# Will this change to a Trainium2 kernel pass its check?

The kernel runs 3 model parts in a row (pe, gru, lumina) on the 8 cores of one Trainium2 chip. It is written with Tile and Bass and kept as a source tree under src/, which a build step joins into one file. The check builds it, runs it in the instruction-level simulator with the race detector on, and compares the outputs with a reference. The source before the change passes.

## The change

~~~diff
--- a/src/lumina/mlp.py
+++ b/src/lumina/mlp.py
@@ -2,49 +2,51 @@
 from src.lumina import config as c
 AF = mybir.ActivationFunctionType
 ALU = mybir.AluOpType
-DOWN = tuple((u, n) for u in range(2) for n in range(3))
-def hidden(nc, a, t, s, stream, tk, m):
-    if m == 0:
+BLOCKS = range(3)
+def hidden(nc, a, t, s, stream, tk, k, first=0):
+    if k == 0:
         for ticket in tk["lw_gu"]:
             stream.need(nc.tensor, ticket)
+    u, m = k // 4, k % 4
+    s.sg.wait(nc.tensor, k - first - 1)
+    s.hd.wait(nc.tensor, k - first - 1)
     for i, name in enumerate(("lw_gate", "lw_up")):
-        out = a.bank(2 * m + i, 256).rearrange("p (s i) -> p s i", s=8)
+        out = a.bank(2 * (k % 2) + i, 128).rearrange("p (s i) -> p s i", s=8)
         for ch in range(c.K):
-            last = nc.tensor.matmul(out, lhsT=t[name][:, ch, 128 * m : 128 * m + 128], rhs=t["lh2_all"][:, :, ch, :], start=ch == 0, stop=ch == c.K - 1)
+            last = nc.tensor.matmul(out, lhsT=t[name][:, ch, 128 * m : 128 * m + 128], rhs=t["lh2_all"][:, :, ch, 16 * u : 16 * u + 16], start=ch == 0, stop=ch == c.K - 1)
         s.pg.up(last)
-def silu(nc, a, t, s, m):
-    s.pg.wait(nc.scalar, 2 * m + 1)
-    s.sg.up(nc.scalar.activation(t["lsg"][:, m, :], a.bank(2 * m, 256), AF.Silu))
-def multiply(nc, a, t, s, m):
-    s.sg.wait(nc.vector, m + 1)
-    s.pg.wait(nc.vector, 2 * m + 2)
-    cut = lambda x: x.rearrange("p (s n i) -> p s n i", s=8, n=2)
-    out = t["lhid"][:, m, :].rearrange("p (n s i) -> p s n i", n=2, s=8)
-    s.hd.up(nc.vector.tensor_tensor(out=out, in0=cut(a.bank(2 * m + 1, 256)), in1=cut(t["lsg"][:, m, :]), op=ALU.mult))
-def down(nc, a, t, s, stream, tk, i, ms=range(4)):
-    u, n = DOWN[i]
+def part(t, name, k):
+    return t[name][:, k % 4, 128 * (k // 4) : 128 * (k // 4) + 128]
+def silu(nc, a, t, s, k, first=0):
+    s.pg.wait(nc.scalar, 2 * (k - first) + 1)
+    s.sg.up(nc.scalar.activation(part(t, "lsg", k), a.bank(2 * (k % 2), 128), AF.Silu))
+def multiply(nc, a, t, s, k, first=0):
+    s.sg.wait(nc.vector, k - first + 1)
+    s.pg.wait(nc.vector, 2 * (k - first) + 2)
+    s.hd.up(nc.vector.tensor_tensor(out=part(t, "lhid", k), in0=a.bank(2 * (k % 2) + 1, 128), in1=part(t, "lsg", k), op=ALU.mult))
+def down(nc, a, t, s, stream, tk, u, n, ms=range(4)):
     for ticket in tk["lw_down"]:
         stream.need(nc.tensor, ticket)
     for m in ms:
-        s.hd.wait(nc.tensor, m + 1)
-        last = nc.tensor.matmul(a.bank(3 * u + n), lhsT=t["lhid"][:, m, 128 * u : 128 * u + 128], rhs=t["lw_down"][:, m, 512 * n : 512 * n + 512], start=m == 0, stop=m == 3)
+        if u == 0:
+            s.hd.wait(nc.tensor, m + 1)
+        last = nc.tensor.matmul(a.bank(4 + n), lhsT=part(t, "lhid", 4 * u + m), rhs=t["lw_down"][:, m, 512 * n : 512 * n + 512], start=m == 0, stop=m == 3)
     if m == 3:
         s.pd.up(last)
-def store(nc, a, t, s, i):
-    u, n = DOWN[i]
-    eng = nc.vector if i % 2 else nc.scalar
-    s.pd.wait(eng, i + 1)
+def store(nc, a, t, s, u, n):
+    eng = nc.vector if n == 1 else nc.scalar
+    s.pd.wait(eng, n + 1)
     out = t[f"lps{u}"][:, 512 * n : 512 * n + 512]
-    (s.s0, s.s1)[u].up(nc.vector.tensor_copy(out, a.bank(3 * u + n)) if i % 2 else nc.scalar.copy(out, a.bank(3 * u + n)))
-def reduce(nc, a, t, k, s):
-    for u, pick in enumerate((k.pick0, k.pick1)):
-        for g in range(4):
-            last = nc.tensor.matmul(a.bank(0, c.W, rows=slice(32 * g, 32 * g + 32)), lhsT=pick[:, 0:32], rhs=t["lpr"][:, u, c.W * g : c.W * g + c.W], start=u == 0, stop=u == 1, skip_group_check=True)
+    s.sent.up(nc.vector.tensor_copy(out, a.bank(4 + n)) if n == 1 else nc.scalar.copy(out, a.bank(4 + n)))
+def reduce(nc, a, t, k, s, u):
+    pick = (k.pick0, k.pick1)[u]
+    for g in range(4):
+        last = nc.tensor.matmul(a.bank(2 * u, c.W, rows=slice(32 * g, 32 * g + 32)), lhsT=pick[:, 0:32], rhs=t["lpr"][:, u, c.W * g : c.W * g + c.W], start=True, stop=True, skip_group_check=True)
     s.pr.up(last)
-def finish(nc, a, t, s):
+def finish(nc, a, t, s, u):
     v = nc.vector
     s.pr.wait(v, 1)
-    s.yt.up(v.tensor_tensor(out=t["lt32"][:, :], in0=a.bank(0, c.W), in1=t["mod5"][:, :], op=ALU.mult))
+    s.yt.up(v.tensor_tensor(out=t["lt32"][:, :], in0=a.bank(2 * u, c.W), in1=t["mod5"][:, :], op=ALU.mult))
     s.yt.wait(v, 1)
-    s.y.up(v.tensor_tensor(out=t["ly"][:, :], in0=t["lxm"][:, :], in1=t["lt32"][:, :], op=ALU.add))
+    s.y.up(v.tensor_tensor(out=t[f"ly{u}"][:, :], in0=t["lxm"][:, :], in1=t["lt32"][:, :], op=ALU.add))
 
--- a/src/lumina/out.py
+++ b/src/lumina/out.py
@@ -1,10 +1,11 @@
 from src.common import exchange
 from src.lumina import config as c
-def send(tc, t, body):
-    sends = [(t["lout"][:, :, c.W * g : c.W * g + c.W], t["ly"][32 * g : 32 * g + 32, :], "R (n i) f -> S (R i) n f", {"n": 2}) for g in range(4)]
-    exchange.publish(tc, sends, [t["lout"][:, :, :]], None, body)
-def store(nc, t, out, here):
+HALF = c.D // 2
+def send(tc, t, u, body):
+    sends = [(t["lout"][:, u, c.W * g : c.W * g + c.W], t[f"ly{u}"][32 * g + 16 * u : 32 * g + 16 * u + 16, :], "R i f -> S (R i) f", None) for g in range(4)]
+    exchange.publish(tc, sends, [t["lout"][:, u, :]], None, body)
+def store(nc, t, out, u, here):
     rows = out.rearrange("(n p) d -> p n d", n=2)
-    nc.sync.dma_start(out=rows[:, 0, :], in_=t["lout"][:, 0, :], cond=here[0])
-    nc.scalar.dma_start(out=rows[:, 1, :], in_=t["lout"][:, 1, :], cond=here[1])
+    nc.sync.dma_start(out=rows[:, u, 0:HALF], in_=t["lout"][:, u, 0:HALF], cond=here[0])
+    nc.scalar.dma_start(out=rows[:, u, HALF:], in_=t["lout"][:, u, HALF:], cond=here[1])
 
--- a/src/lumina/plan.py
+++ b/src/lumina/plan.py
@@ -68,6 +68,7 @@
     "lps1": ("B", 46080, (128, 1536), BF),
     "lpr": ("B", 49152, (128, 2, 1536), BF),
     "lout": ("B", 55296, (128, 2, 1536), BF),
-    "ly": ("B", 64512, (128, 384), BF),
+    "ly0": ("B", 64512, (128, 384), BF),
+    "ly1": ("B", 62464, (128, 384), BF),
 }
 
--- a/src/lumina/sections.py
+++ b/src/lumina/sections.py
@@ -58,36 +58,52 @@
         ln.store(nc, a, t, s, t["lh2_own"][:, :, :], 4, 3)
         warm(nc, a, t, 20)
         close(nc, a, s, done, "dve pe pool", [(s.ho, ["lh2_own"])])
-def feed_forward(tc, a, t, k, ins, stream, tk):
+def first_tile(tc, a, t, k, ins, stream, tk):
     nc = tc.nc
-    s = Sems(tc, "lm", own="s0 s1 fin", pe="pg pd", act="sg", dve="hd")
+    s = Sems(tc, "lm", own="sent hd fin", pe="pg pd", act="sg")
     done = {}
     a.used.clear()
-    with tc.tile_critical(name="lumina_mlp", done=done):
-        for m in range(4):
-            mlp.hidden(nc, a, t, s, stream, tk, m)
-            if m == 0:
+    with tc.tile_critical(name="lumina_mlp_0", done=done):
+        for i in range(5):
+            mlp.hidden(nc, a, t, s, stream, tk, i)
+            if i == 0:
                 s.pg.wait(nc.sync, 1)
                 tk |= load.mlp_down(nc, t, ins, stream)
-            mlp.silu(nc, a, t, s, m)
-            mlp.multiply(nc, a, t, s, m)
-        for i in range(3):
-            mlp.down(nc, a, t, s, stream, tk, i, range(3))
-        for i in range(3):
-            mlp.down(nc, a, t, s, stream, tk, i, (3,))
-        for i in range(3, 6):
-            mlp.down(nc, a, t, s, stream, tk, i)
-        for i in range(6):
-            mlp.store(nc, a, t, s, i)
-        warm(nc, a, t, 10)
-        close(nc, a, s, done, "dve act pe", [(s.s0, ["lps0"]), (s.s1, ["lps1"])])
-def finish(tc, a, t, k):
+            mlp.silu(nc, a, t, s, i)
+            mlp.multiply(nc, a, t, s, i)
+        for n in mlp.BLOCKS:
+            mlp.down(nc, a, t, s, stream, tk, 0, n)
+            mlp.store(nc, a, t, s, 0, n)
+        close(nc, a, s, done, "dve act pe", [(s.sent, ["lps0"]), (s.hd, [0, 1, "lsg", "lhid"])])
+def second_tile(tc, a, t, k, stream, tk):
     nc = tc.nc
-    s = Sems(tc, "lf", own="y fin", pe="pr", dve="yt")
+    s = Sems(tc, "ln", own="hd fin", pe="pg", act="sg")
     done = {}
     a.used.clear()
-    with tc.tile_critical(name="lumina_sum", done=done):
-        mlp.reduce(nc, a, t, k, s)
-        mlp.finish(nc, a, t, s)
-        close(nc, a, s, done, "dve pe", [(s.y, ["ly"])])
+    with tc.tile_critical(name="lumina_mlp_1", done=done):
+        for i in range(5, 8):
+            mlp.hidden(nc, a, t, s, stream, tk, i, 5)
+            mlp.silu(nc, a, t, s, i, 5)
+            mlp.multiply(nc, a, t, s, i, 5)
+        close(nc, a, s, done, "dve act pe", [(s.hd, [0, 1, "lsg", "lhid"])])
+def second_down(tc, a, t, k, stream, tk):
+    nc = tc.nc
+    s = Sems(tc, "lq", own="sent fin", pe="pd")
+    done = {}
+    a.used.clear()
+    with tc.tile_critical(name="lumina_mlp_2", done=done):
+        for n in mlp.BLOCKS:
+            mlp.down(nc, a, t, s, stream, tk, 1, n)
+            mlp.store(nc, a, t, s, 1, n)
+        warm(nc, a, t, 8)
+        close(nc, a, s, done, "dve act pe", [(s.sent, ["lps1"])])
+def finish(tc, a, t, k, u):
+    nc = tc.nc
+    s = Sems(tc, f"lf{u}", own="y fin", pe="pr", dve="yt")
+    done = {}
+    a.used.clear()
+    with tc.tile_critical(name=f"lumina_sum_{u}", done=done):
+        mlp.reduce(nc, a, t, k, s, u)
+        mlp.finish(nc, a, t, s, u)
+        close(nc, a, s, done, "dve pe", [(s.y, [f"ly{u}"])])
 
--- a/src/schedule.py
+++ b/src/schedule.py
@@ -61,8 +61,13 @@
     arrived = exchange.gather(tc, t["lh2_all"][:, :, :, :], t["lh2_own"][:, :, :], "R p q i -> S p R q i")
     for store in (*pe_out.store(nc, y0, outs[0], pid == 0), nc.sync.dma_start(out=outs[1][:, :], in_=y1[:, :], cond=pid == 0)):
         order.behind(tc, store, arrived, "output stores run beside lumina's MLP, not beside its exchanges")
-    sections.feed_forward(tc, a, t, k, ins, stream, tk)
-    exchange.scatter(tc, [(t["lpr"][:, u, :], t[f"lps{u}"][:, :]) for u in range(2)], "R (S i) f -> S (R i) f")
-    l_out.send(tc, t, lambda: sections.finish(tc, a, t, k))
-    l_out.store(nc, t, outs[2], (pid == 0, pid_act == 0))
+    sums = lambda u, body: exchange.scatter(tc, [(t["lpr"][:, u, :], t[f"lps{u}"][:, :])], "R (S i) f -> S (R i) f", body)
+    here = pid == 0, pid_act == 0
+    sums(0, lambda: sections.first_tile(tc, a, t, k, ins, stream, tk))
+    sections.second_tile(tc, a, t, k, stream, tk)
+    l_out.send(tc, t, 0, lambda: sections.finish(tc, a, t, k, 0))
+    sums(1, lambda: sections.second_down(tc, a, t, k, stream, tk))
+    l_out.send(tc, t, 1, lambda: sections.finish(tc, a, t, k, 1))
+    for u in range(2):
+        l_out.store(nc, t, outs[2], u, here)
 
~~~

## Review

The diff adds tile ly1 at B offset 62464 beside lout at 55296 and ly0 at 64512 in src/lumina/plan.py. From the plan around the hunk: which tiles occupy pool B near 62464, and how large is each?

~~~text
$ cat -n src/lumina/plan.py | sed -n '1,75p'
1	from src.common.arena import BF, F32, I32
2	EARLY = {
3	    "w_mod": ("A", 0, (128, 12, 1152), BF),
4	    "modv": ("D", 14336, (65, 384), F32),
5	    "bmod": ("D", 64512, (65, 384), BF),
6	    "lvrow": ("D", 18688, (12, 128), BF),
7	    "condb": ("D", 18944, (128, 12), BF),
8	    "lwraw": ("C", 0, (128, 12, 576), BF),
9	    "lgrow": ("C", 13824, (3, 128), BF),
10	    "lcs": ("C", 14080, (128, 2, 2, 32), BF),
11	    "lcsdup": ("C", 14336, (128, 2, 2, 128), BF),
12	    "modrow": ("C", 15360, (72, 128), F32),
13	    "cosL": ("C", 15872, (128, 256), BF),
14	    "sinL": ("D", 18944, (128, 256), BF),
15	    "modT": ("D", 15104, (128, 72), F32),
16	    "scaleT": ("D", 15392, (128, 72), F32),
17	    "modb": ("D", 15680, (128, 72), BF),
18	    "lbias": ("D", 3904, (128, 16), F32),
19	    "lgv": ("D", 3968, (128, 4), F32),
20	    "lraw": ("D", 4000, (128, 12), F32),
21	    "lmv": ("D", 4064, (128, 4), F32),
22	    "lbv": ("D", 64512, (1, 192), BF),
23	    "lgp": ("D", 64256, (1, 128), BF),
24	    "lgs": ("D", 3008, (1, 4), BF),
25	    "lsb": ("D", 2944, (128, 4), F32),
26	    "lflag": ("D", 2976, (1, 1), I32),
27	    "lwqkv": ("D", 31744, (128, 6, 576), BF),
28	}
29	PLAN = {
30	    "lw_oa": ("A", 0, (128, 8, 1536), BF),
31	    "lw_ob": ("A", 24576, (128, 4, 1536), BF),
32	    "lw_gate": ("B", 0, (128, 12, 512), BF),
33	    "lw_up": ("B", 12288, (128, 12, 512), BF),
34	    "lw_down": ("A", 36864, (128, 4, 1536), BF),
35	    "mod2": ("D", 4096, (128, 384), F32),
36	    "mod3": ("D", 5632, (128, 384), F32),
37	    "mod4": ("D", 7168, (128, 384), F32),
38	    "mod5": ("D", 8704, (128, 384), F32),
39	    "lt32": ("D", 10240, (128, 384), F32),
40	    "lxm": ("D", 11776, (128, 384), F32),
41	    "lh1": ("D", 15872, (128, 384), BF),
42	    "hn_own": ("A", 36864, (128, 6, 32), BF),
43	    "hn_all": ("D", 22528, (128, 8, 6, 32), BF),
44	    "hn2": ("A", 37248, (128, 6, 256), BF),
45	    "lqg": ("A", 40320, (128, 3, 256), BF),
46	    "lsq": ("A", 41856, (128, 3, 256), BF),
47	    "lq0": ("A", 43392, (128, 3, 256), BF),
48	    "lrs": ("A", 44928, (128, 3, 256), BF),
49	    "ltmp": ("A", 46464, (128, 3, 256), BF),
50	    "lrope": ("A", 48000, (128, 3, 256), BF),
51	    "lk2": ("A", 49536, (64, 256), BF),
52	    "lV": ("A", 50048, (128, 2, 320), BF),
53	    "lP": ("A", 51328, (128, 3, 2, 256), BF),
54	    "lln": ("B", 59392, (128, 768), F32),
55	    "lnmx": ("A", 54400, (128, 4), BF),
56	    "lnmT": ("A", 54432, (128, 256), BF),
57	    "lrc": ("A", 54944, (128, 3, 256), F32),
58	    "lsend": ("A", 58016, (128, 8, 2, 32), BF),
59	    "lrecv": ("A", 59040, (128, 8, 2, 32), BF),
60	    "lrb": ("A", 60064, (128, 4, 32), BF),
61	    "lmodh": ("B", 27648, (128, 384), F32),
62	    "lh2": ("B", 29184, (128, 384), BF),
63	    "lh2_own": ("B", 29952, (128, 12, 32), BF),
64	    "lh2_all": ("B", 30720, (128, 8, 12, 32), BF),
65	    "lsg": ("B", 36864, (128, 4, 256), F32),
66	    "lhid": ("B", 40960, (128, 4, 256), BF),
67	    "lps0": ("B", 43008, (128, 1536), BF),
68	    "lps1": ("B", 46080, (128, 1536), BF),
69	    "lpr": ("B", 49152, (128, 2, 1536), BF),
70	    "lout": ("B", 55296, (128, 2, 1536), BF),
71	    "ly": ("B", 64512, (128, 384), BF),
72	}
~~~

src/lumina/plan.py ends lln at 59392 + 768 x 4 = 62464 and lout at 55296 + 6144 = 61440, so neither covers ly1 at 62464 to 63232; other plans were not shown. From that offset: which entries over src/ place memory in pool B between 62464 and 65280?

~~~text
$ grep -rnE '"B", ?[0-9]|\("B"|'"'"'B'"'"'' src
src/pe/plan.py:13:    "w_up0": ("B", 0, (128, 8, 2048), BF),
src/pe/plan.py:14:    "w_up1": ("B", 32768, (128, 8, 2048), BF),
src/gru/plan.py:3:    "w_in": ("B", 0, (128, 6, 2304), BF),
src/gru/plan.py:4:    "w_back": ("B", 27648, (128, 6, 2304), BF),
src/gru/plan.py:5:    "gw_o": ("B", 55296, (128, 6, 768), BF),
src/lumina/plan.py:32:    "lw_gate": ("B", 0, (128, 12, 512), BF),
src/lumina/plan.py:33:    "lw_up": ("B", 12288, (128, 12, 512), BF),
src/lumina/plan.py:54:    "lln": ("B", 59392, (128, 768), F32),
src/lumina/plan.py:61:    "lmodh": ("B", 27648, (128, 384), F32),
src/lumina/plan.py:62:    "lh2": ("B", 29184, (128, 384), BF),
src/lumina/plan.py:63:    "lh2_own": ("B", 29952, (128, 12, 32), BF),
src/lumina/plan.py:64:    "lh2_all": ("B", 30720, (128, 8, 12, 32), BF),
src/lumina/plan.py:65:    "lsg": ("B", 36864, (128, 4, 256), F32),
src/lumina/plan.py:66:    "lhid": ("B", 40960, (128, 4, 256), BF),
src/lumina/plan.py:67:    "lps0": ("B", 43008, (128, 1536), BF),
src/lumina/plan.py:68:    "lps1": ("B", 46080, (128, 1536), BF),
src/lumina/plan.py:69:    "lpr": ("B", 49152, (128, 2, 1536), BF),
src/lumina/plan.py:70:    "lout": ("B", 55296, (128, 2, 1536), BF),
src/lumina/plan.py:71:    "ly": ("B", 64512, (128, 384), BF),
~~~

The grep answers with gw_o in src/gru/plan.py line 5: 55296 + 6 x 768 x 2 = 64512 bytes, so ly1 at 62464 lies inside gw_o where ly did not; w_up1 ends at 32768 + 32768 = 65536. From gw_o: who reads and frees it, and where are plans attached and released?

~~~text
$ grep -rnE 'gw_o|PLAN|\.place\(|\.free\(|\.release\(|release|class Arena|"lln"|\[.ly|lout' src
src/pe/plan.py:2:PLAN = {
src/gru/plan.py:2:PLAN = {
src/gru/plan.py:5:    "gw_o": ("B", 55296, (128, 6, 768), BF),
src/gru/load.py:14:    k["gw_o"] = chunked(ins["gru_w_o"], t["gw_o"], stream, sp)
src/gru/out.py:8:    for ticket in tk["gw_o"]:
src/gru/out.py:12:            last = nc.tensor.matmul(a.bank(bank, w, rows=slice(0, 64)), lhsT=t["gtr"][:, q, :], rhs=t["gw_o"][:, q, at : at + w], start=q == 0, stop=q == c.K - 1)
src/gru/out.py:22:            last = nc.tensor.matmul(a.bank(0, c.OUT_W, rows=slice(32 * g, 32 * g + 32)), lhsT=t["glast"][:, q, :], rhs=t["gw_o"][:, q, at : at + c.OUT_W], start=q == 0, stop=q == c.K - 1, skip_group_check=True)
src/schedule.py:9:from src.gru.plan import PLAN as GRU_PLAN
src/schedule.py:14:from src.lumina.plan import PLAN as LUMINA_PLAN
src/schedule.py:17:from src.pe.plan import PLAN as PE_PLAN
src/schedule.py:23:    t = a.place(PE_PLAN)
src/schedule.py:24:    a.place(LUMINA_EARLY)
src/schedule.py:25:    a.place(GRU_PLAN)
src/schedule.py:26:    a.place(LUMINA_PLAN)
src/common/arena.py:18:class Arena:
src/common/consts.py:7:PLAN = {
src/common/consts.py:17:        t = arena.place(PLAN)
src/lumina/sections.py:92:        close(nc, a, s, done, "dve pe", [(s.y, ["ly"])])
src/lumina/mlp.py:49:    s.y.up(v.tensor_tensor(out=t["ly"][:, :], in0=t["lxm"][:, :], in1=t["lt32"][:, :], op=ALU.add))
src/lumina/plan.py:29:PLAN = {
src/lumina/plan.py:54:    "lln": ("B", 59392, (128, 768), F32),
src/lumina/plan.py:70:    "lout": ("B", 55296, (128, 2, 1536), BF),
src/lumina/qkv.py:45:    tmp = t["lln"][:, 256 * js[0] : 256 * (js[-1] + 1)]
src/lumina/out.py:4:    sends = [(t["lout"][:, :, c.W * g : c.W * g + c.W], t["ly"][32 * g : 32 * g + 32, :], "R (n i) f -> S (R i) n f", {"n": 2}) for g in range(4)]
src/lumina/out.py:5:    exchange.publish(tc, sends, [t["lout"][:, :, :]], None, body)
src/lumina/out.py:8:    nc.sync.dma_start(out=rows[:, 0, :], in_=t["lout"][:, 0, :], cond=here[0])
src/lumina/out.py:9:    nc.scalar.dma_start(out=rows[:, 1, :], in_=t["lout"][:, 1, :], cond=here[1])
~~~

The grep shows gw_o read in src/gru/out.py lines 12 and 22, and plans placed in src/schedule.py lines 23 to 26; no explicit release appeared. From the schedule hunk: in what order do the sections and exchanges run, and does the GRU end before the first use of lout or ly1?

~~~text
$ cat -n src/schedule.py | sed -n '19,72p'
19	    nc = tc.nc
20	    Sems.start()
21	    a = Arena(nc)
22	    k = Consts(tc, a)
23	    t = a.place(PE_PLAN)
24	    a.place(LUMINA_EARLY)
25	    a.place(GRU_PLAN)
26	    a.place(LUMINA_PLAN)
27	    nc.vector.memset(t["ones"][:, :], 1.0)
28	    nc.vector.memset(t["V"][:, :, 64:128], 1.0)
29	    k.early(nc)
30	    k.sums(nc)
31	    tc.no_sync_barrier()
32	    stream = Stream(tc)
33	    def before_mix():
34	        tk = front.section(tc, a, t, k, ins, stream)
35	        tc.no_sync_barrier()
36	        load.own_rows(nc, t, ins)
37	        pid = nc.sync.partition_id()
38	        tc.no_sync_barrier()
39	        attention_true_max.again(tc, a, t, k)
40	        return tk, (pid, nc.scalar.partition_id())
41	    tk, (pid, pid_act) = exchange.scatter(tc, [(t["recv"][:, :, :], t["send"][:, :, :])], body=before_mix)
42	    back.section(tc, a, t, k, ins, stream, tk)
43	    every = mod.gather(tc, t)
44	    mlp_section.section(tc, a, t, k, ins, stream, tk, every)
45	    tc.no_sync_barrier()
46	    y0, y1 = pe_out.buffers(nc), gru_out.buffer(nc)
47	    to_first(tc, pe_out.sends_g(t, y0[0]), [y0[0][:, :]], "y0")
48	    tc.no_sync_barrier()
49	    def before_norm():
50	        tc.no_sync_barrier()
51	        gru_section.section(tc, a, t, k, ins, stream, tk, every)
52	    exchange.gather(tc, t["hn_all"][:, :, :, :], t["hn_own"][:, :, :], "R p q i -> S p R q i", hold=True, body=before_norm)
53	    tc.no_sync_barrier()
54	    to_first(tc, pe_out.sends_e(t, y0[1]) + gru_out.sends(t, y1), [y0[1][:, :], y1[:, :]], "y1")
55	    flag = l_true_max.load_flag(nc, t)
56	    def before_heads():
57	        sections.attend(tc, a, t, k, ins, stream, tk)
58	        l_true_max.again(tc, a, t, k, flag)
59	    exchange.scatter(tc, [(t["lrecv"][:, :, :, :], t["lsend"][:, :, :, :])], "R p S n i -> S p R n i", before_heads)
60	    sections.project(tc, a, t, k, stream, tk)
61	    arrived = exchange.gather(tc, t["lh2_all"][:, :, :, :], t["lh2_own"][:, :, :], "R p q i -> S p R q i")
62	    for store in (*pe_out.store(nc, y0, outs[0], pid == 0), nc.sync.dma_start(out=outs[1][:, :], in_=y1[:, :], cond=pid == 0)):
63	        order.behind(tc, store, arrived, "output stores run beside lumina's MLP, not beside its exchanges")
64	    sections.feed_forward(tc, a, t, k, ins, stream, tk)
65	    exchange.scatter(tc, [(t["lpr"][:, u, :], t[f"lps{u}"][:, :]) for u in range(2)], "R (S i) f -> S (R i) f")
66	    l_out.send(tc, t, lambda: sections.finish(tc, a, t, k))
67	    l_out.store(nc, t, outs[2], (pid == 0, pid_act == 0))
~~~

The diff calls Sems, close, wait and up with the counts hd, sent, pg and pd. What does src/common/exchange.py do with bodies in scatter and publish?

~~~text
$ cat -n src/common/exchange.py | sed -n '1,60p'
1	ALL = [list(range(8))]
2	def nothing():
3	    return None
4	def scatter(tc, pairs, pattern="R p S f -> S p R f", body=nothing):
5	    with tc.collective(replica_groups=ALL, shared_outs=[r for r, _ in pairs], sems=len(pairs)) as cc:
6	        made = body()
7	        for (recv, send), sem in zip(pairs, cc.sems):
8	            n = cc.remote_dma_broadcast_einops(recv, send, remote_sem=sem, rearrange=pattern)
9	            cc.wait_inc(sem, n, acquire=[recv])
10	    return made
11	def gather(tc, recv, send, pattern="R p f -> S p R f", hold=False, body=nothing):
12	    with tc.collective(replica_groups=ALL, shared_outs=[recv], sems=1) as cc:
13	        body()
14	        n = cc.remote_dma_broadcast_einops(recv, send, remote_sem=cc.sems[0], repeat=pattern)
15	        return cc.wait_inc(cc.sems[0], n, acquire=[recv], block_collective=hold)
16	def publish(tc, sends, wholes, stream="outputs", body=nothing):
17	    with tc.collective(replica_groups=ALL, shared_outs=wholes, sems=1, stream=stream) as cc:
18	        body()
19	        n = 0
20	        for recv, send, pattern, sizes in sends:
21	            n += cc.remote_dma_broadcast_einops(recv, send, remote_sem=cc.sems[0], repeat=pattern, sizes=sizes)
22	        cc.wait_inc(cc.sems[0], n, acquire=wholes)
~~~

src/schedule.py runs gru_section at line 51 ahead of attend, project and the MLP, and src/common/exchange.py runs each body inside its collective before the sends. From Sems and close in the diff: how do src/common/sems.py's up, wait and own count, and when is a semaphore reused?

~~~text
$ cat -n src/common/sems.py | sed -n '1,60p'
1	ENGINES = {"pe": "tensor", "act": "scalar", "dve": "vector", "pool": "gpsimd"}
2	class Sem:
3	    def __init__(self, tc, name):
4	        self.sem = tc.alloc_semaphore(name)
5	        self.n = self.base = 0
6	        self.seen = {}
7	    def rebase(self):
8	        self.base = self.n
9	        return self
10	    def count(self):
11	        return self.n - self.base
12	    def up(self, inst, by=1):
13	        inst.then_inc(self.sem, by)
14	        self.n += by
15	        return self.count()
16	    def wait(self, engine, value):
17	        key = str(engine.engine)
18	        value += self.base
19	        if value > self.base and value > self.seen.get(key, 0):
20	            engine.wait_ge(self.sem, value)
21	            self.seen[key] = value
22	class Sems:
23	    banks = {}
24	    @classmethod
25	    def start(cls):
26	        cls.banks.clear()
27	    def __init__(self, tc, section, own="", **by_engine):
28	        for name in own.split():
29	            setattr(self, name, Sem(tc, f"{section}_{name}"))
30	        for engine, names in by_engine.items():
31	            bank = self.banks.setdefault(engine, [])
32	            for i, name in enumerate(names.split()):
33	                if i == len(bank):
34	                    bank.append(Sem(tc, f"{engine}_{i}"))
35	                assert not hasattr(self, name), name
36	                setattr(self, name, bank[i].rebase())
37	def close(nc, a, s, done, engines, early=(), dram=(), most=None, late=()):
38	    named = [n for _, names in early for n in names]
39	    for sem, names in early:
40	        done[(sem.sem, sem.n)] = a.whole(*names)
41	    if most:
42	        done[(most.sem, most.n)] = a.touched(*named, *late)
43	    for e in engines.split():
44	        s.fin.up(getattr(nc, ENGINES[e]).drain(fusable=True))
45	    done[(s.fin.sem, s.fin.n)] = (a.whole(*late) if most else a.touched(*named)) + list(dram)
~~~

src/common/sems.py lines 30 to 36 share engine semaphores across sections with a running base, while own names are allocated per section; close maps counts to a.whole and a.touched. From those two names and Arena, imported in src/schedule.py: what do whole, touched and bank return in src/common/arena.py?

~~~text
$ cat -n src/common/arena.py | sed -n '1,75p'
1	from concourse import mybir
2	BF = mybir.dt.bfloat16
3	F32 = mybir.dt.float32
4	I32 = mybir.dt.int32
5	SIZE = {BF: 2, F32: 4, I32: 4}
6	REGIONS = {"A": (0, 65536), "B": (65536, 65536), "C": (131072, 16384), "D": (147456, 65344)}
7	TOTAL = 212800
8	BANK = 512
9	class Tensors(dict):
10	    def __init__(self, used):
11	        super().__init__()
12	        self.used = used
13	    def __getitem__(self, name):
14	        self.used.add(name)
15	        return super().__getitem__(name)
16	    def read(self, name):
17	        return super().__getitem__(name)
18	class Arena:
19	    def __init__(self, nc):
20	        self.nc = nc
21	        base = -(-nc.sbuf_base // 32) * 32
22	        self.slab = nc.alloc_sbuf_tensor("arena_slab", [128, TOTAL], mybir.dt.uint8)
23	        self.base = base
24	        self.pairs = [nc.alloc_psum_tensor(f"banks{2 * i}{2 * i + 1}", [128, 2 * BANK], F32) for i in range(4)]
25	        self.used = set()
26	        self.t = Tensors(self.used)
27	    def place(self, plan):
28	        for name, (region, offset, shape, dtype) in plan.items():
29	            start, room = REGIONS[region]
30	            size = SIZE[dtype]
31	            for n in shape[1:]:
32	                size *= n
33	            assert offset % 32 == 0 and offset + size <= room, (name, offset, size, room)
34	            assert name not in self.t, name
35	            self.t[name] = self.nc.alloc_sbuf_tensor_at(name, list(shape), dtype, offset=self.base + start + offset)
36	        return self.t
37	    def bank(self, i, cols=BANK, rows=slice(0, 128), at=0):
38	        start = BANK * (i % 2) + at
39	        assert start + cols <= 2 * BANK
40	        self.used.add(i // 2)
41	        return self.pairs[i // 2][rows, start : start + cols]
42	    def bank_bf(self, i, cols=2 * BANK, rows=slice(0, 128), at=0):
43	        return self.bank(i, cols // 2, rows, at // 2).bitcast(BF)
44	    def whole(self, *names):
45	        out = []
46	        for n in names:
47	            x = self.pairs[n] if isinstance(n, int) else dict.__getitem__(self.t, n)
48	            out.append(x[tuple(slice(None) for _ in x.shape)])
49	        return out
50	    def touched(self, *but):
51	        names = [n for n in self.used if n not in but]
52	        return self.whole(*sorted(names, key=str))
~~~

src/common/arena.py lines 24 and 47 to 52 make each integer a pair of banks, so 0 and 1 in close cover banks 0 to 3, and place allocates each tensor, with its name, shape and dtype, at a fixed offset. From warm, pick and the Sems names in the diff: which bank does warm write, what columns do the picks hold, and are lm, ln, lq or lf taken already?

~~~text
$ grep -rnE 'def warm|warm\(|pick[01]?\b|Sems\(|\.bank\(7|alloc_semaphore|"warm|def behind' src
src/pe/front.py:22:    s = Sems(tc, "pf", own="ws fg fin", pe="bm tr ct pj rt nr pv st2 po fl qt", act="be ht cs qb vv ex ln qs",
src/pe/front.py:34:                warm(nc, a, t, i, 7)
src/pe/attention.py:84:    warm(nc, a, t, 7)
src/pe/attention.py:88:    warm(nc, a, t, 6)
src/pe/mlp_section.py:9:    s = Sems(tc, "pm", own="ge yt y fin", pe="mt gt lt lp up dn yr", pool="ld", dve="mc lf lw lc se gm xm lq ls lb lf2")
src/pe/back.py:8:    s = Sems(tc, "pb", own="h2 mv fin", pe="vt mb pj fm tr xr sd", act="vec xc", dve="pp st ag fi fo hr", pool="ve rs")
src/pe/back.py:24:        warm(nc, a, t, 4, 0)
src/gru/section.py:11:    s = Sems(tc, "g", own="ho fin", pe="pb pt pr pz pn pe pl dn fm ht bt", act="r z n hl da", dve="dv h t1 t2 zh om on hm yp yl fy y st fi fo hr",
src/gru/section.py:33:                warm(nc, a, t, 1)
src/gru/section.py:86:        warm(nc, a, t, 6)
src/common/warm.py:1:def warm(nc, a, t, n, bank=7, times=4):
src/common/stream.py:10:            self.rings[key] = [0, [self.tc.alloc_semaphore(f"load_{key.split('.')[-1]}_{i}") for i in range(DEPTH)]]
src/common/order.py:2:def behind(tc, later, earlier, reason):
src/common/consts.py:5:MATS = ("ident", "rot", "head_mean", "pick0", "pick1")
src/common/consts.py:40:        for pick in (self.pick0, self.pick1):
src/common/consts.py:41:            v.memset(pick[:, 0:32], 0.0)
src/common/consts.py:44:            for pick, at in ((self.pick0, 0), (self.pick1, 16)):
src/common/consts.py:45:                v.tensor_reduce(out=pick[:, at : at + 16], in_=by16, axis=AX.X, op=ALU.add)
src/common/sems.py:4:        self.sem = tc.alloc_semaphore(name)
src/lumina/sections.py:6:    s = Sems(tc, "la", own="sd fin", pe="pj pv ms st2 po", act="q0 lr rs ex ln rc", dve="h2 on vs sq qg tt ro")
src/lumina/sections.py:20:        warm(nc, a, t, 18)
src/lumina/sections.py:45:    s = Sems(tc, "lo", own="ho fin", pe="pj fm ht", dve="rb m4 xt xm st fi fo hs hr", pool="rv rp")
src/lumina/sections.py:59:        warm(nc, a, t, 20)
src/lumina/sections.py:63:    s = Sems(tc, "lm", own="s0 s1 fin", pe="pg pd", act="sg", dve="hd")
src/lumina/sections.py:82:        warm(nc, a, t, 10)
src/lumina/sections.py:86:    s = Sems(tc, "lf", own="y fin", pe="pr", dve="yt")
src/lumina/mlp.py:40:    for u, pick in enumerate((k.pick0, k.pick1)):
src/lumina/mlp.py:42:            last = nc.tensor.matmul(a.bank(0, c.W, rows=slice(32 * g, 32 * g + 32)), lhsT=pick[:, 0:32], rhs=t["lpr"][:, u, c.W * g : c.W * g + c.W], start=u == 0, stop=u == 1, skip_group_check=True)
src/lumina/mod.py:17:            last = nc.tensor.matmul(a.bank(7, c.W, rows=slice(32 * n, 32 * n + 1)), lhsT=t["condb"][:, ch : ch + 1], rhs=t["w_mod"][:, ch, c.W * n : c.W * n + c.W], start=ch == 0, stop=False)
src/lumina/mod.py:22:        last = nc.tensor.matmul(a.bank(7, c.W, rows=row), lhsT=t["ones"][row, 0:1], rhs=t["bmod"][row, :], start=False, stop=True)
src/lumina/mod.py:28:        s.mv.up(nc.scalar.copy(t["modv"][row, :], a.bank(7, c.W, rows=row)))
src/lumina/qkv.py:39:    rot = a.bank(7, 512) if n == 2 else a.bank(6, 256, at=256)
src/lumina/qkv.py:52:    rot = (a.bank(7, 512) if n == 2 else a.bank(6, 256, at=256)).rearrange("p (j q) -> p j q", j=n)
~~~

Picks fill columns 0 to 15 and 16 to 31 (src/common/consts.py lines 41 to 45), warm defaults to bank 7, and no other Sems section is called lm, ln, lq or lf. From tile_critical in the diff and tc.collective in src/common/exchange.py: where does the library define their done counts, shared_outs and stream, and which lines restrict nesting or order?

~~~text
$ grep -rnE 'def (tile_critical|collective|wait_inc|remote_dma_broadcast_einops|alloc_semaphore|no_sync_barrier)|shared_outs|block_collective|\bdone:|class .*Collective' lib/concourse
(library or docs, not printed)
~~~

The grep pointed to bass.py lines 811 to 855, tile_rust.pyi lines 849 to 854 and open_sends.py line 656, whose message concerns sends still open and block_collective; nothing yet shows nesting or order. From the four smaller collectives of the diff: what count of open sends does open_sends.py refuse?

~~~text
$ cat -n lib/concourse/open_sends.py | sed -n '598,672p'
(library or docs, not printed)
~~~

open_sends.py lines 621 to 661 gave no numeric limit: refusal concerns a ring reset beneath sends counting on their own local_sem, which src/common/exchange.py does not pass. The grep over lib/concourse pointed to tile_critical at tile_rust.pyi line 849. Do lines 845 to 920 say how done counts release tiles, and whether engine order between sections can change?

~~~text
$ cat -n lib/concourse/tile_rust.pyi | sed -n '845,922p'
(library or docs, not printed)
~~~

The tile_rust.pyi lines gave only the signature and did not show release or order. Following the done argument and the collectives' shared_outs: do the docs state when a done count releases a tensor, whether partial views of one tensor are told apart, and whether sections or collectives may be reordered?

~~~text
$ grep -rnE 'done=|`done`|shared_outs|reorder|program order|tile_critical.*(order|wait|engine)|collective.*(order|nest|stream|deadlock)' docs
(library or docs, not printed)
~~~

The docs grep showed that done lists tensors as whole ones, that values count from a section's entry, and that Tile can issue out of traced order; it did not show whether partial views are told apart or whether sections sharing a raw semaphore stay in order. Does the changed kernel pass the check?

## Verdict

1. The change splits the MLP into two row tiles, each with its own sum exchange and output publish.
2. Memory: ly1 covers B 62464 to 63232. lln ends at 59392 + 3072 = 62464 and lout at 61440. gw_o (55296 to 64512) contains ly1, but src/schedule.py line 51 traces the GRU earlier; Tile's tracking of that overlap was not read.
3. Banks: arena.py lines 47 to 52 make 0 and 1 in close mean banks 0 to 3. Hidden k uses banks 2(k%2) and 2(k%2)+1 and waits sg and hd at k-first-1 where that is above 0, so block k-2 is finished there; for blocks 5 and 6 Sem.wait emits nothing, and their order after blocks 3 and 4 is left to the section's entry. Down uses 4 to 6, warm 7.
4. lhid is released at hd 5 while down still reads it. Those reads take columns 0 to 127; k 5 to 7 write 128 to 255, so no bytes meet.
5. Values: consts.py lines 41 to 45 put pick1 in columns 16 to 31, matching the slice 32g+16u.
6. Counts: sent and fin mix engines, but close uses their totals. hd rises on vector.
7. Heaviest risk, open: sums(1)'s second_down and finish 0 share pe_0 (sems.py lines 30 to 36), with no barrier and no common tile. If Tile swapped them, the DVE wait of finish 0 would be met by a down matmul. Traced order likely holds, so a pass is the likelier outcome.
8. Also open: entry waits across sections and sizes=None in publish, both likely harmless.

Forecast: passes.

## The check

~~~text
tile_stack_pe_gru_lumina.py: 50 modules, 2239 lines
Relative error of output 0 in the simulator: 3.136e-03
Relative error of output 1 in the simulator: 4.564e-03
Relative error of output 2 in the simulator: 5.013e-03
1 passed
~~~

## What the pass rests on

The verdict run printed 1 passed, so the open order between second_down and finish 0 did no harm there; why was not shown. From the third block of a section on, the hd wait in hidden orders the rewrite of a bank after multiply. From that wait: where does the library raise RaceCondition, and does it judge by clocks of orderings or by overlapping times?

~~~text
$ grep -rnE 'RaceCondition|SemaphoreRace|class .*[Rr]ace|happens.before|vector clock' lib/concourse
(library or docs, not printed)
~~~

The grep pointed to race_detector.pyi lines 41 to 141 for the exceptions and the RaceDetector class; it did not show by what the detector judges. Following that class: do lines 41 to 120 say which accesses count as a race and what PsumBankConflict means for two engines in one bank?

~~~text
$ cat -n lib/concourse/race_detector.pyi | sed -n '41,120p'
(library or docs, not printed)
~~~

From the hd wait that guards bank reuse: where does src/lumina/mlp.py hold that wait, and what other PE waits stand between multiply of block 0 and hidden of block 2?

~~~text
$ cat -n src/lumina/mlp.py | sed -n '1,52p'
1	from concourse import mybir
2	from src.lumina import config as c
3	AF = mybir.ActivationFunctionType
4	ALU = mybir.AluOpType
5	BLOCKS = range(3)
6	def hidden(nc, a, t, s, stream, tk, k, first=0):
7	    if k == 0:
8	        for ticket in tk["lw_gu"]:
9	            stream.need(nc.tensor, ticket)
10	    u, m = k // 4, k % 4
11	    s.sg.wait(nc.tensor, k - first - 1)
12	    s.hd.wait(nc.tensor, k - first - 1)
13	    for i, name in enumerate(("lw_gate", "lw_up")):
14	        out = a.bank(2 * (k % 2) + i, 128).rearrange("p (s i) -> p s i", s=8)
15	        for ch in range(c.K):
16	            last = nc.tensor.matmul(out, lhsT=t[name][:, ch, 128 * m : 128 * m + 128], rhs=t["lh2_all"][:, :, ch, 16 * u : 16 * u + 16], start=ch == 0, stop=ch == c.K - 1)
17	        s.pg.up(last)
18	def part(t, name, k):
19	    return t[name][:, k % 4, 128 * (k // 4) : 128 * (k // 4) + 128]
20	def silu(nc, a, t, s, k, first=0):
21	    s.pg.wait(nc.scalar, 2 * (k - first) + 1)
22	    s.sg.up(nc.scalar.activation(part(t, "lsg", k), a.bank(2 * (k % 2), 128), AF.Silu))
23	def multiply(nc, a, t, s, k, first=0):
24	    s.sg.wait(nc.vector, k - first + 1)
25	    s.pg.wait(nc.vector, 2 * (k - first) + 2)
26	    s.hd.up(nc.vector.tensor_tensor(out=part(t, "lhid", k), in0=a.bank(2 * (k % 2) + 1, 128), in1=part(t, "lsg", k), op=ALU.mult))
27	def down(nc, a, t, s, stream, tk, u, n, ms=range(4)):
28	    for ticket in tk["lw_down"]:
29	        stream.need(nc.tensor, ticket)
30	    for m in ms:
31	        if u == 0:
32	            s.hd.wait(nc.tensor, m + 1)
33	        last = nc.tensor.matmul(a.bank(4 + n), lhsT=part(t, "lhid", 4 * u + m), rhs=t["lw_down"][:, m, 512 * n : 512 * n + 512], start=m == 0, stop=m == 3)
34	    if m == 3:
35	        s.pd.up(last)
36	def store(nc, a, t, s, u, n):
37	    eng = nc.vector if n == 1 else nc.scalar
38	    s.pd.wait(eng, n + 1)
39	    out = t[f"lps{u}"][:, 512 * n : 512 * n + 512]
40	    s.sent.up(nc.vector.tensor_copy(out, a.bank(4 + n)) if n == 1 else nc.scalar.copy(out, a.bank(4 + n)))
41	def reduce(nc, a, t, k, s, u):
42	    pick = (k.pick0, k.pick1)[u]
43	    for g in range(4):
44	        last = nc.tensor.matmul(a.bank(2 * u, c.W, rows=slice(32 * g, 32 * g + 32)), lhsT=pick[:, 0:32], rhs=t["lpr"][:, u, c.W * g : c.W * g + c.W], start=True, stop=True, skip_group_check=True)
45	    s.pr.up(last)
46	def finish(nc, a, t, s, u):
47	    v = nc.vector
48	    s.pr.wait(v, 1)
49	    s.yt.up(v.tensor_tensor(out=t["lt32"][:, :], in0=a.bank(2 * u, c.W), in1=t["mod5"][:, :], op=ALU.mult))
50	    s.yt.wait(v, 1)
51	    s.y.up(v.tensor_tensor(out=t[f"ly{u}"][:, :], in0=t["lxm"][:, :], in1=t["lt32"][:, :], op=ALU.add))
~~~

For two engines, lines 41 to 120 make PsumBankConflict an unordered pair of accesses, reads too, that meet in the same bank and the same group of 32 partitions; they also carry a sender's engine clock, so orderings likely decide it. Line 12 of src/lumina/mlp.py holds the hd wait, with sg on line 11 as the other bank wait. Without line 12, does the detector report bank 1 at block 2?

From the third block of a section on, line 12 of src/lumina/mlp.py makes PE wait for multiply of block k-2 before hidden of block k rewrites bank 2(k%2)+1, which multiply reads on nc.vector (line 26). The sg wait on line 11 covers silu's read of the even bank and leaves that vector read unordered. With line 12 gone, the up matmul of block 2 can write bank 1 beside multiply of block 0, so the race detector should likely raise a RaceCondition, likely PsumBankConflict, in lumina_mlp_0.

~~~diff
--- a/src/lumina/mlp.py
+++ b/src/lumina/mlp.py
@@ -9,7 +9,6 @@
             stream.need(nc.tensor, ticket)
     u, m = k // 4, k % 4
     s.sg.wait(nc.tensor, k - first - 1)
-    s.hd.wait(nc.tensor, k - first - 1)
     for i, name in enumerate(("lw_gate", "lw_up")):
         out = a.bank(2 * (k % 2) + i, 128).rearrange("p (s i) -> p s i", s=8)
         for ch in range(c.K):
~~~

The build likely succeeds and the simulator stops with a race on banks01 between a matmul from line 16 and the vector tensor_tensor of line 26, likely at block 2 of the first tile.

~~~text
tile_stack_pe_gru_lumina.py: 50 modules, 2238 lines
E   concourse.bass_interp.WorkerRaceCondition: Worker process crashed during simulation: 1 (exit code 1), 2 (exit code 1), 3 (exit code 1), 4 (exit code 1), 5 (exit code 1), 6 (exit code 1), 7 (exit code 1), 8 (exit code 1)
E   Worker 1 raised bass_rust.PsumBankConflict: PSUM bank conflict (core 0): PE WRITE(banks01) and the earlier DVE READ(banks01) both use PSUM bank 1, partitions 0-31, and nothing orders them: the earlier instruction is DVE instruction #315 and engine PE is only synchronized with DVE instructions through #314. Two engines may not access one 2048-byte PSUM bank within the same 32-partition quadrant at the same time, reads included and whether or not their bytes overlap (here partitions 0-127 on DVE and 0-127 on PE): the bank is one single-ported RAM per partition and the hardware does not arbitrate. On trn2 the NEFF runs to completion and NRT reports TRAINIUM_NC_ERROR_TYPE_PSUM_COLLISION (NRT_EXEC_COMPLETED_WITH_ERR, code 1004), a colliding read can return corrupted data and a colliding Activation or DVE write is mostly dropped; measured for every pairing of a PE write, an Activation read or write and a DVE read or write in one block, clean across quadrants and across banks. Order the two with a semaphore wait, or put them on different banks. (neuron-cc's scheduler fences such pairs, 
E   Prior Instruction I-5303 : DVE TensorTensor wait:S[lo_fin]>=3 out=[dt.bfloat16@timed_kernel/lhid_253_set:[[1024, 128], [1, 128]]] in=[dt.float32@banks01_set+512:[[1024, 128], [1, 128]], dt.float32@timed_kernel/lsg_252_set:[[1024, 128], [1, 128]]] op=AluOpType.mult  update:S[lm_hd]++1 layer=timed_kernel
E   Current Instruction I-5346 :  PE Matmult out=[dt.float32@banks01_set+512:[[1024, 128], [1, 128]]] in=[dt.bfloat16@timed_kernel/lh2_all_251_set:[[3072, 128], [384, 8], [1, 16]], dt.bfloat16@timed_kernel/lw_up_220_set+256:[[6144, 128], [1, 128]]] start_tensor_calc=True stop_tensor_calc=False tile_size=(128, 128) tile_position=(0, 0)  layer=timed_kernel
E   Prior READ AP: PhysicalAccessPattern(ap=[[1024, 128], [1, 128]], offset=512, dtype=dt.float32, dynamic_ap_info=None, memref='banks01', memsetref='banks01_set', shape_register=None, bass_ap=None)
E   Current WRITE AP: PhysicalAccessPattern(ap=[[1024, 128], [1, 128]], offset=512, dtype=dt.float32, dynamic_ap_info=None, memref='banks01', memsetref='banks01_set', shape_register=None, bass_ap=None)
E   Prior Instruction Traceback:
E     File "test_sim_stack_pe_gru_lumina.py", line 1161, in test_tile_stack_pe_gru_lumina
E       _rtest()
E     File "test_sim_stack_pe_gru_lumina.py", line 867, in test_tile_stack_pe_gru_lumina
E       _ret = tile_stack_pe_gru_lumina_kernel(tc, ins, outs)
E     File "src/main.py:8, in tile_stack_pe_gru_lumina_kernel
E       schedule__run(tc, ins, outs)
E     File "src/schedule.py:66, in schedule__run
E       sums(0, lambda: lumina_sections__first_tile(tc, a, t, k, ins, stream, tk))
E     File "src/schedule.py:64, in <lambda>
E       sums = lambda u, body: common_exchange__scatter(tc, [(t["lpr"][:, u, :], t[f"lps{u}"][:, :])], "R (S i) f -> S (R i) f", body)
E     File "src/common/exchange.py:6, in common_exchange__scatter
E       made = body()
E     File "src/schedule.py:66, in <lambda>
E       sums(0, lambda: lumina_sections__first_tile(tc, a, t, k, ins, stream, tk))
E     File "src/lumina/sections.py:73, in lumina_sections__first_tile
E       lumina_mlp__multiply(nc, a, t, s, i)
E     File "src/lumina/mlp.py:25, in lumina_mlp__multiply
E       s.hd.up(nc.vector.tensor_tensor(out=lumina_mlp__part(t, "lhid", k), in0=a.bank(2 * (k % 2) + 1, 128), in1=lumina_mlp__part(t, "lsg", k), op=lumina_mlp__ALU.mult))
E   Current Instruction Traceback:
E     File "test_sim_stack_pe_gru_lumina.py", line 1161, in test_tile_stack_pe_gru_lumina
E       _rtest()
E     File "test_sim_stack_pe_gru_lumina.py", line 867, in test_tile_stack_pe_gru_lumina
E       _ret = tile_stack_pe_gru_lumina_kernel(tc, ins, outs)
E     File "src/main.py:8, in tile_stack_pe_gru_lumina_kernel
E       schedule__run(tc, ins, outs)
E     File "src/schedule.py:66, in schedule__run
E       sums(0, lambda: lumina_sections__first_tile(tc, a, t, k, ins, stream, tk))
E     File "src/schedule.py:64, in <lambda>
E       sums = lambda u, body: common_exchange__scatter(tc, [(t["lpr"][:, u, :], t[f"lps{u}"][:, :])], "R (S i) f -> S (R i) f", body)
E     File "src/common/exchange.py:6, in common_exchange__scatter
E       made = body()
E     File "src/schedule.py:66, in <lambda>
E       sums(0, lambda: lumina_sections__first_tile(tc, a, t, k, ins, stream, tk))
...
E       lumina_mlp__hidden(nc, a, t, s, stream, tk, i)
E     File "src/lumina/mlp.py:15, in lumina_mlp__hidden
E       last = nc.tensor.matmul(out, lhsT=t[name][:, ch, 128 * m : 128 * m + 128], rhs=t["lh2_all"][:, :, ch, 16 * u : 16 * u + 16], start=ch == 0, stop=ch == lumina_config__K - 1)
E   (The other workers' errors are in this exception's `raised`, and on stderr.)
1 failed
~~~

## Why

The run of the changed kernel passed but does not isolate every order. One mechanism is borne out: in src/lumina/mlp.py, hidden of block 2 writes banks 0 and 1 again after block 0 used them, and line 12 makes PE wait on hd, which multiply raises on nc.vector after reading bank 1. With only line 12 removed, the run stopped with PsumBankConflict on bank 1 of banks01, between the DVE read of multiply and a PE write that nothing ordered; the sg wait of line 11 remained. What keeps finish 0 and second_down apart on pe_0 was not isolated, nor were ly1's overlap with gw_o and the early release of lhid. Within one section of these runs, PE's rewrite of a bank that multiply had read held behind a wait on hd, and failed with that wait removed.

Read before the verdict: src/lumina/plan.py:1-75, src/schedule.py:19-72, src/common/exchange.py:1-60, src/common/sems.py:1-60, src/common/arena.py:1-75, lib/concourse/open_sends.py:598-672, lib/concourse/tile_rust.pyi:845-922.
